# Will this change to a Trainium2 kernel pass its check?

The kernel runs 3 model parts in a row (falcon3, mt5d, qwen306) on the 8 cores of one Trainium2 chip. It is written with Tile and Bass and kept as a source tree under src/, which a build step joins into one file. The check builds it, runs it in the instruction-level simulator with the race detector on, and compares the outputs with a reference. The source before the change passes.

## The change

~~~diff
--- a/src/schedule.py
+++ b/src/schedule.py
@@ -22,8 +22,8 @@
         k.c.load(k)
         load.qkv(k)
         load.wo(k)
+        m_load.memory(k)
         load.gate_up(k, 0)
-        m_load.memory(k)
         k.c.make_rest(k)
         front.run(k, attention.start)
         front.own_x(k)
@@ -70,10 +70,12 @@
     p = k.m
     with Section(k):
         tables(k, LN_EXP)
+        down.product(k, range(6, 13))
+    with Section(k):
+        k.w.hold_sent(p.cv2)
         m_load.first(k)
         k.w.hold_for(k.f.part_in)
         m_load.second(k)
-        down.product(k, range(6, 13))
         qkv.begin(k, reduce.add_up(k, 0, 6, 4, k.V))
         qkv.mask(k)
         down.product(k, (13,))
@@ -86,7 +88,7 @@
     memory.tail(k)
     with Section(k):
         qkv.query(k, "wq", h, 4)
-        warm(k, 7, 16)
+        warm(k, 7, 10)
     with Section(k):
         m_attention.run(k)
         out.add_to_x(k, "wo", 7)
~~~

## Review

The diff alters three places in src/schedule.py: the call m_load.memory moves ahead of load.gate_up, down.product(k, range(6, 13)) now ends the first mt5d Section while k.w.hold_sent(p.cv2) opens a new one ahead of m_load.first, and warm shrinks. What do the lines around these hunks order, and which Sections surround them?

~~~text
$ cat -n src/schedule.py | sed -n '1,80p'
1	from src.common.consts import Consts
2	from src.common.exchange import Exchange
3	from src.common.kernel import Kernel
4	from src.common.lines import Section
5	from src.common.norms import Columns
6	from src.common.warm import warm
7	from src.falcon3 import attention, down, ffn, front, load, plan, reduce, wo
8	from src.mt5d import attention as m_attention, cross, ffn as m_ffn, load as m_load, memory, out, plan as m_plan, qkv, reduce as m_reduce
9	from src.qwen306 import attention as q_attention, cache, ffn as q_ffn, load as q_load, plan as q_plan, qkv as q_qkv
10	LN_EXP, SILU, GELU = "natural_log_exp_and_others", "silu_and_others", "gelu_apprx_tanh_and_others"
11	def tables(k, name):
12	    k.act.preload_act_table_set(name)
13	def falcon3(k):
14	    p = k.f
15	    with Section(k):
16	        tables(k, LN_EXP)
17	        k.rank = k.pe.partition_id()
18	        load.x(k)
19	        k.c.make(k)
20	        load.gain(k)
21	        load.turn_rows(k)
22	        k.c.load(k)
23	        load.qkv(k)
24	        load.wo(k)
25	        load.gate_up(k, 0)
26	        m_load.memory(k)
27	        k.c.make_rest(k)
28	        front.run(k, attention.start)
29	        front.own_x(k)
30	        warm(k, 7, 2)
31	        attention.first(k)
32	        k.section.uses("PVAG", *k.c.all)
33	    attention.send(k, 0)
34	    with Section(k):
35	        attention.second(k)
36	    attention.send(k, 1)
37	    with Section(k):
38	        memory.turn(k)
39	        warm(k, 4, 4)
40	        memory.project(k)
41	    for t in range(2):
42	        with Section(k):
43	            if t == 0:
44	                k.w.hold_sent(p.mix[1])
45	                load.gate_up(k, 1, "gate")
46	            wo.run(k, t)
47	        wo.send(k, t)
48	    with Section(k):
49	        wo.squares(k)
50	        wo.residual(k)
51	        warm(k, 4, 20)
52	    wo.send_squares(k)
53	    wo.send_residual(k)
54	    with Section(k):
55	        ffn.start(k, 0)
56	    with Section(k):
57	        k.w.hold_sent(p.x1g[1])
58	        ffn.start(k, 1)
59	        load.gate_up(k, 1, "up")
60	        for group in (2, 3):
61	            load.gate_up(k, group)
62	        load.down(k)
63	        ffn.finish(k, lambda: tables(k, SILU))
64	        down.first(k)
65	        down.product(k, (4, 5))
66	        k.G.wait(p.down_in[7])
67	    memory.send(k)
68	    down.send(k, 0, 6)
69	def mt5d(k):
70	    p = k.m
71	    with Section(k):
72	        tables(k, LN_EXP)
73	        m_load.first(k)
74	        k.w.hold_for(k.f.part_in)
75	        m_load.second(k)
76	        down.product(k, range(6, 13))
77	        qkv.begin(k, reduce.add_up(k, 0, 6, 4, k.V))
78	        qkv.mask(k)
79	        down.product(k, (13,))
80	        h = p.norm.end(k.bank[5], p.h[:])
~~~

The lines show the Sections before line 80: memory.send and down.send(k, 0, 6) at lines 67-68 precede the first mt5d Section, where loads stand ahead of down.product; the lines after 80 were not shown. The diff adds k.w.hold_sent(p.cv2) behind a split. Where are hold_sent, hold_for, cv2 and part_in defined, and who else uses them?

~~~text
$ grep -rnE 'hold_sent|hold_for|cv2|part_in|def sent|class Section|class Stream' src
src/schedule.py:44:                k.w.hold_sent(p.mix[1])
src/schedule.py:57:        k.w.hold_sent(p.x1g[1])
src/schedule.py:74:        k.w.hold_for(k.f.part_in)
src/schedule.py:98:        k.w.hold_sent(p.v)
src/schedule.py:128:        k.w.hold_sent(k.m.hn)
src/schedule.py:130:        k.w.hold_sent(k.m.next)
src/schedule.py:174:    into = (*f.mix_all, *f.x1_all, f.ssq_all, f.x1_own, f.part_in, m.k_all, *m.v_all, m.ck_all, m.cv_all, m.h_all, m.part_in, m.next_in, q.sum1, q.sum2)
src/common/lines.py:21:class Section:
src/common/stream.py:3:class Stream:
src/common/stream.py:17:    def hold_sent(self, tensor):
src/common/stream.py:21:    def hold_for(self, *tensors):
src/mt5d/reduce.py:7:    k.V.wait(added(k, b, lambda s: p.part_in[:, s, :], 144))
src/mt5d/reduce.py:16:    k.section.uses("P", p.part_in, p.y1T, c.ident)
src/mt5d/plan.py:14:        self.cv2 = X.take("m_cv2", [32, 384], BF16, (F_ATT, F_DOWN))
src/mt5d/plan.py:30:        self.part_in = B.take("m_part_in", [128, 8, 144], BF16, (M_FFN, Q_ATT))
src/mt5d/memory.py:25:    for t, n, dst, bank in ((0, 128, p.cv, 7), (1, 32, p.cv2, 5)):
src/mt5d/memory.py:32:    k.section.uses("VA", p.ck, p.cv, p.cv2, k.bank[5], k.bank[6], k.bank[7])
src/mt5d/memory.py:37:    k.x.gather(k.tail_all[:, :], p.cv2[:], "R p f -> S (R p) f")
src/mt5d/ffn.py:43:    k.x.scatter(p.part_in[:], p.part[:].rearrange("p s i n -> p s (i n)"), "R p S f -> S p R f")
src/falcon3/down.py:37:    k.x.scatter(p.part_in[:, :, 32 * lo:32 * hi], p.part[:, :, 32 * lo:32 * hi], "R p S f -> S p R f", block)
src/falcon3/reduce.py:7:        k.pe.matmul(b[:, 0:n], c.ident[:], p.part_in[:, s, 32 * lo:32 * hi], start=s == 0, stop=False)
src/falcon3/reduce.py:12:    k.section.uses("P", p.part_in, p.x1_own, c.ident)
src/falcon3/plan.py:19:        self.part_in = a.region("E", 0).take("f_part_in", [128, 8, 512], BF16, (F_DOWN, M_SELF))
~~~

The grep placed hold_sent and hold_for at src/common/stream.py lines 17 and 21 and cv2 in src/mt5d/plan.py line 14, sent from src/mt5d/memory.py line 37. What does hold_sent make the weight stream wait on, and on which engine or queue does that wait stand?

~~~text
$ cat -n src/common/stream.py | sed -n '1,60p'
1	from src.common.lines import Counter
2	DEPTH = 4
3	class Stream:
4	    def __init__(self, k):
5	        self.k, self.line = k, k.S
6	        self.slots = [Counter(k, f"w{i}") for i in range(DEPTH)]
7	        self.i = 0
8	    def load(self, tensor, dst, src):
9	        slot = self.slots[self.i % DEPTH]
10	        self.i += 1
11	        self.line.wait((slot, slot.n))
12	        mark = slot.up(self.line.eng.dma_start(out=dst, in_=src), 16)
13	        self.k.section.finish(mark, tensor)
14	        return mark
15	    def hold(self, *marks):
16	        self.line.wait(*marks)
17	    def hold_sent(self, tensor):
18	        sp = self.line.eng
19	        sp.clobber_nop([sp.lower_ap(tensor[:])])
20	        self.k.section.uses("P", tensor)
21	    def hold_for(self, *tensors):
22	        sp = self.line.eng
23	        sp.keepalive_nop([sp.lower_ap(t[:]) for t in tensors])
24	        self.k.section.uses("P", *tensors)
25	class Batch:
26	    def __init__(self, k, name):
27	        self.k, self.count, self.tensors = k, Counter(k, name), {}
28	    def load(self, tensor, dst, src):
29	        self.count.up(self.k.act.dma_start(out=dst, in_=src), 16)
30	        self.tensors[id(tensor)] = tensor
31	    def close(self):
32	        mark = (self.count, self.count.n)
33	        self.k.section.finish(mark, *self.tensors.values())
34	        return mark
~~~

The grep placed class Section at src/common/lines.py line 21, and the diff ends one Section after down.product and opens another. What does closing and opening a Section order between engines, and what does it do with uses?

~~~text
$ cat -n src/common/lines.py | sed -n '1,75p'
1	class Counter:
2	    def __init__(self, k, name):
3	        self.sem, self.n, self.base = k.tc.alloc_semaphore(name), 0, 0
4	        k.counters.append(self)
5	    def up(self, ins, by=1):
6	        ins.then_inc(self.sem, by)
7	        self.n += by
8	        return self, self.n
9	class Line(Counter):
10	    def __init__(self, k, eng, name):
11	        super().__init__(k, name)
12	        self.eng, self.seen, self.name = eng, {}, name
13	    def wait(self, *marks):
14	        for m in marks:
15	            if m is None:
16	                continue
17	            who, n = m
18	            if n > who.base and n > self.seen.get(who, 0):
19	                self.eng.wait_ge(who.sem, n - who.base)
20	                self.seen[who] = n
21	class Section:
22	    def __init__(self, k):
23	        self.k, self.done, self.rest = k, {}, {}
24	    def __enter__(self):
25	        for c in self.k.counters:
26	            c.base = c.n
27	        self.body = self.k.tc.tile_critical(done=self.done)
28	        self.body.__enter__()
29	        self.k.section = self
30	        return self
31	    def finish(self, mark, *tensors):
32	        who, n = mark
33	        self.done.setdefault((who.sem, n - who.base), []).extend(t[:] for t in tensors)
34	    def uses(self, engines, *tensors):
35	        for t in tensors:
36	            self.rest.setdefault(id(t), (t, set()))[1].update(engines)
37	    def __exit__(self, *exc):
38	        if exc[0] is None:
39	            for c in self.k.counters:
40	                if c.n > c.base:
41	                    self.finish((c, c.n))
42	            for t, engines in self.rest.values():
43	                lines = [getattr(self.k, e) for e in engines]
44	                lines = [c for c in lines if c.n > c.base]
45	                assert lines, f"no engine of {engines} has a mark here: {t.name}"
46	                for c in lines:
47	                    self.finish((c, c.n), t)
48	        self.k.section = None
49	        return self.body.__exit__(*exc)
~~~

The diff moves down.product(k, range(6, 13)) ahead of the loads, and the grep placed a scatter into part_in at src/falcon3/down.py line 37. Which tiles, banks and semaphores does down.product read, write and wait on?

~~~text
$ cat -n src/falcon3/down.py | sed -n '1,60p'
1	from src.common.tokens import pairs
2	def move(k, i, b, full):
3	    p = k.f
4	    line, copy = (k.V, k.dve.tensor_copy) if i % 2 else (k.A, k.act.copy)
5	    line.wait(full)
6	    for at, n in ((0, 24), (24, 8)):
7	        src = b[:, 8 * at:8 * at + 8 * n].rearrange("p (s n) -> p s n", s=8)
8	        last = copy(p.part[:, :, 32 * i + at:32 * i + at + n], src)
9	    p.bank_free[i % 4] = line.up(last)
10	def matmul(k, i, j):
11	    p = k.f
12	    k.P.wait(p.hid_in[j], p.down_in[j])
13	    return k.pe.matmul(k.bank[i % 4][:, 0:256], p.down[:, j, pairs(i)], p.hid[:, j, :], start=j == 0, stop=j == 7)
14	def first(k):
15	    p = k.f
16	    k.P.wait(*(p.bank_free[i] for i in range(4)))
17	    for j in range(8):
18	        for i in range(4):
19	            mm = matmul(k, i, j)
20	            if j == 7:
21	                move(k, i, k.bank[i], k.P.up(mm))
22	    k.section.uses("P", p.down)
23	    k.section.uses("VA", p.part)
24	def product(k, tiles):
25	    p = k.f
26	    for i in tiles:
27	        k.P.wait(p.bank_free[i % 4])
28	        for j in range(8):
29	            mm = matmul(k, i, j)
30	        move(k, i, k.bank[i % 4], k.P.up(mm))
31	    k.section.uses("P", p.down, p.hid)
32	    k.section.uses("VA", p.part)
33	    for i in tiles:
34	        k.section.uses("V" if i % 2 else "A", k.bank[i % 4])
35	def send(k, lo, hi, block=False):
36	    p = k.f
37	    k.x.scatter(p.part_in[:, :, 32 * lo:32 * hi], p.part[:, :, 32 * lo:32 * hi], "R p S f -> S p R f", block)
~~~

The three reads showed that hold_sent clobbers the tensor on SP and adds a P use, Section marks restart from base, and down.product(k, range(6, 13)) needs marks of P, V and A. Open hazards are overlap of cv2's bytes with m_load.first, semaphore bases at the new split, and P-bank waits. What do m_load.first, second and memory load, and into which lines?

~~~text
$ grep -rnE . src/mt5d/load.py
1:def plain(k, name, source, pieces=1):
2:    dst = getattr(k.m, name)
3:    src = k.ins["mt5d_" + source].rearrange("(k p) n -> p k n", p=128)
4:    n = dst.shape[1] // pieces
5:    k.m.w_in[name] = [k.w.load(dst, dst[:, n * i:n * i + n], src[:, n * i:n * i + n]) for i in range(pieces)]
6:def paired(k, name, source, pieces=1):
7:    dst = getattr(k.m, name)
8:    src = k.ins["mt5d_" + source].rearrange("(c p m) n -> p c (m n)", p=128, m=2)
9:    rows, n = dst[:].rearrange("p (c m) n -> p c (m n)", m=2), 3 // pieces
10:    k.m.w_in[name] = [k.w.load(dst, rows[:, n * i:n * i + n], src[:, n * i:n * i + n]) for i in range(pieces)]
11:def memory(k):
12:    p, ins = k.m, k.ins
13:    p.w_in["mem"] = [k.w.load(p.mem, p.mem[:, 0, :], ins["mt5d_mem"][0:128, :]),
14:                     k.w.load(p.mem, p.mem[0:32, 1, :], ins["mt5d_mem"][128:160, :])]
15:    paired(k, "wck", "w_ck")
16:    paired(k, "wcv", "w_cv")
17:def first(k):
18:    for n in "kvq":
19:        paired(k, "w" + n, "w_" + n, 3)
20:def second(k):
21:    plain(k, "wo", "w_o", 3)
22:    paired(k, "wcq", "w_cq", 3)
23:def third(k):
24:    plain(k, "wco", "w_co", 3)
25:    paired(k, "gate", "w_gate")
26:    paired(k, "up", "w_up")
27:    plain(k, "down", "w_down")
~~~

The diff names p.cv2, which src/mt5d/plan.py line 14 takes from X with lifetime F_ATT to F_DOWN. In which regions do cv2 and the tiles filled by the first loads lie, and what lifetimes do they have?

~~~text
$ cat -n src/mt5d/plan.py | sed -n '1,60p'
1	from src.common.arena import BF16, F32
2	from src.common.stages import F_ATT, F_DOWN, F_DOWN2, F_FFN, F_FFN2, F_FRONT, M_CO, M_CROSS, M_FFN, M_MID, M_OUT, M_QKV, M_SELF, Q_ATT, Q_QKV
3	class Plan:
4	    def __init__(self, a):
5	        self.w_in = {}
6	        D = a.region("D")
7	        self.mem = D.take("m_mem", [128, 2, 768], BF16, (F_FRONT, F_ATT))
8	        self.memT = D.take("m_memT", [128, 6, 160], BF16, (F_FRONT, F_ATT))
9	        self.wck = D.take("m_wck", [128, 6, 384], BF16, (F_FRONT, F_ATT))
10	        self.wcv = D.take("m_wcv", [128, 6, 384], BF16, (F_FRONT, F_ATT))
11	        X = a.region("X")
12	        self.ck = X.take("m_ck", [128, 3, 160], BF16, (F_ATT, F_DOWN))
13	        self.cv = X.take("m_cv", [128, 384], BF16, (F_ATT, F_DOWN))
14	        self.cv2 = X.take("m_cv2", [32, 384], BF16, (F_ATT, F_DOWN))
15	        D = a.region("D")
16	        self.ck_all = D.take("m_ck_all", [128, 8, 480], BF16, (F_FFN, M_CROSS))
17	        self.cv_all = D.take("m_cv_all", [128, 8, 384], BF16, (F_FFN, M_CROSS))
18	        self.cv_tail = D.take("m_cv_tail", [128, 768], BF16, (F_FFN, M_CROSS))
19	        A = a.region("A")
20	        for n, last in (("wq", M_QKV), ("wk", M_QKV), ("wv", M_QKV), ("wo", M_MID), ("wcq", M_MID)):
21	            setattr(self, n, A.take("m_" + n, [128, 6, 768], BF16, (F_FFN, last)))
22	        B = a.region("B0")
23	        self.wco = B.take("m_wco", [128, 6, 768], BF16, (F_FFN2, M_CO))
24	        self.gate = B.take("m_gate", [128, 6, 256], BF16, (F_FFN2, M_FFN))
25	        self.up = B.take("m_up", [128, 6, 256], BF16, (F_FFN2, M_FFN))
26	        self.down = B.take("m_down", [128, 2, 768], BF16, (F_FFN2, M_FFN))
27	        self.k_all = B.take("m_k_all", [128, 8, 144], BF16, (M_QKV, M_SELF))
28	        self.v_all = [B.take(f"m_v_all{u}", [96, 768], BF16, (M_QKV, M_SELF)) for u in range(2)]
29	        self.h_all = B.take("m_h_all", [128, 8, 144], BF16, (M_CO, M_FFN))
30	        self.part_in = B.take("m_part_in", [128, 8, 144], BF16, (M_FFN, Q_ATT))
31	        self.next_in = B.take("m_next_in", [128, 8, 96], BF16, (M_FFN, Q_QKV))
32	        S = a.region("S", 4, 4)
33	        live = (F_DOWN2, Q_ATT)
34	        self.x = S.take("m_x", [128, 6, 32], F32, live)
35	        self.h = S.take("m_h", [128, 6, 32], BF16, live)
36	        self.hg = S.take("m_hg", [128, 6, 32], F32, live)
37	        self.sq = S.take("m_sq", [128, 6, 32], BF16, live)
38	        self.r = S.take("m_r", [128, 32], F32, live)
39	        self.q = S.take("m_q", [128, 6, 32], BF16, live)
40	        self.mix = S.take("m_mix", [128, 6, 32], BF16, live)
41	        self.mask = S.take("m_mask", [128, 192], F32, live)
42	        self.small = S.take("m_small", [128, 16], F32, live)
43	        S = a.region("S", 13, 8)
44	        self.k = S.take("m_k", [128, 6, 24], BF16, (M_QKV, M_SELF))
45	        self.v = S.take("m_v", [32, 768], BF16, (M_QKV, M_SELF))
46	        self.s = [S.take(f"m_s{i}", [128, 192], F32, (M_SELF, M_SELF)) for i in range(3)]
47	        self.p = [S.take(f"m_p{i}", [128, 192], BF16, (M_SELF, M_SELF)) for i in range(3)]
48	        self.pT = [S.take(f"m_pT{i}", [96, 2, 128], BF16, (M_SELF, M_SELF)) for i in range(3)]
49	        S = a.region("S", 13, 8)
50	        self.cp = [S.take(f"m_cp{i}", [128, 640], BF16, (M_CROSS, M_CROSS)) for i in range(3)]
51	        self.cpT = [S.take(f"m_cpT{i}", [128, 5, 128], BF16, (M_CROSS, M_CROSS)) for i in range(3)]
52	        E = a.region("E", 8, 8)
53	        self.hn = E.take("m_hn", [128, 6, 24], BF16, (M_CO, M_FFN))
54	        self.hid = E.take("m_hid", [128, 2, 192], BF16, (M_FFN, M_FFN))
55	        self.g = [E.take(f"m_g{i}", [128, 192], F32, (M_FFN, M_FFN)) for i in range(2)]
56	        self.part = E.take("m_part", [128, 8, 6, 24], BF16, (M_FFN, Q_ATT))
57	        self.next = E.take("m_next", [128, 6, 16], BF16, (M_FFN, Q_ATT))
58	        self.y1T = E.take("m_y1T", [128, 6, 24], BF16, (M_OUT, Q_ATT))
59	        self.y1r = E.take("m_y1r", [24, 768], BF16, (M_OUT, Q_ATT))
~~~

The plan's X.take and region calls decide where cv2 and part_in are placed, as src/mt5d/plan.py line 14 and src/falcon3/plan.py line 19 indicate. Where are take and region defined?

~~~text
$ grep -rnE 'def take|def region|def clobber|tile_critical|alloc_semaphore|F_DOWN|M_SELF|F_FFN|free_at|release' src
src/qwen306/plan.py:2:from src.common.stages import F_FFN2, M_CO, M_CROSS, M_FFN, M_MID, M_QKV, M_SELF, Q_ATT, Q_FFN, Q_OUT, Q_QKV
src/qwen306/plan.py:7:        self.v_past = B.take("q_v_past", [128, 16, 4, 128], BF16, (F_FFN2 + 1, Q_ATT))
src/qwen306/plan.py:8:        self.k_rows = B.take("q_k_rows", [128, 16, 4, 128], BF16, (F_FFN2 + 1, Q_QKV))
src/qwen306/plan.py:10:        self.kT = C.take("q_kT", [128, 16, 512], BF16, (M_SELF, Q_ATT))
src/qwen306/plan.py:11:        self.gate = C.take("q_gate", [128, 8, 384], BF16, (M_SELF, Q_FFN))
src/qwen306/plan.py:12:        self.up = C.take("q_up", [128, 8, 384], BF16, (M_SELF, Q_FFN))
src/qwen306/plan.py:16:        late = (M_SELF, Q_OUT)
src/qwen306/qkv.py:5:def take_x(k, bank):
src/common/stages.py:1:F_FRONT, F_ATT, F_WO, F_WO2, F_FFN, F_FFN2, F_DOWN, F_DOWN2 = range(8)
src/common/stages.py:2:M_QKV, M_SELF, M_MID, M_CROSS, M_CO, M_FFN, M_OUT = range(8, 15)
src/common/arena.py:26:    def region(self, name, at=0.0, size=None):
src/common/arena.py:35:    def take(self, name, shape, dtype, live):
src/common/lines.py:3:        self.sem, self.n, self.base = k.tc.alloc_semaphore(name), 0, 0
src/common/lines.py:27:        self.body = self.k.tc.tile_critical(done=self.done)
src/mt5d/plan.py:2:from src.common.stages import F_ATT, F_DOWN, F_DOWN2, F_FFN, F_FFN2, F_FRONT, M_CO, M_CROSS, M_FFN, M_MID, M_OUT, M_QKV, M_SELF, Q_ATT, Q_QKV
src/mt5d/plan.py:12:        self.ck = X.take("m_ck", [128, 3, 160], BF16, (F_ATT, F_DOWN))
src/mt5d/plan.py:13:        self.cv = X.take("m_cv", [128, 384], BF16, (F_ATT, F_DOWN))
src/mt5d/plan.py:14:        self.cv2 = X.take("m_cv2", [32, 384], BF16, (F_ATT, F_DOWN))
src/mt5d/plan.py:16:        self.ck_all = D.take("m_ck_all", [128, 8, 480], BF16, (F_FFN, M_CROSS))
src/mt5d/plan.py:17:        self.cv_all = D.take("m_cv_all", [128, 8, 384], BF16, (F_FFN, M_CROSS))
src/mt5d/plan.py:18:        self.cv_tail = D.take("m_cv_tail", [128, 768], BF16, (F_FFN, M_CROSS))
src/mt5d/plan.py:21:            setattr(self, n, A.take("m_" + n, [128, 6, 768], BF16, (F_FFN, last)))
src/mt5d/plan.py:23:        self.wco = B.take("m_wco", [128, 6, 768], BF16, (F_FFN2, M_CO))
src/mt5d/plan.py:24:        self.gate = B.take("m_gate", [128, 6, 256], BF16, (F_FFN2, M_FFN))
src/mt5d/plan.py:25:        self.up = B.take("m_up", [128, 6, 256], BF16, (F_FFN2, M_FFN))
src/mt5d/plan.py:26:        self.down = B.take("m_down", [128, 2, 768], BF16, (F_FFN2, M_FFN))
src/mt5d/plan.py:27:        self.k_all = B.take("m_k_all", [128, 8, 144], BF16, (M_QKV, M_SELF))
src/mt5d/plan.py:28:        self.v_all = [B.take(f"m_v_all{u}", [96, 768], BF16, (M_QKV, M_SELF)) for u in range(2)]
src/mt5d/plan.py:33:        live = (F_DOWN2, Q_ATT)
src/mt5d/plan.py:44:        self.k = S.take("m_k", [128, 6, 24], BF16, (M_QKV, M_SELF))
src/mt5d/plan.py:45:        self.v = S.take("m_v", [32, 768], BF16, (M_QKV, M_SELF))
src/mt5d/plan.py:46:        self.s = [S.take(f"m_s{i}", [128, 192], F32, (M_SELF, M_SELF)) for i in range(3)]
src/mt5d/plan.py:47:        self.p = [S.take(f"m_p{i}", [128, 192], BF16, (M_SELF, M_SELF)) for i in range(3)]
src/mt5d/plan.py:48:        self.pT = [S.take(f"m_pT{i}", [96, 2, 128], BF16, (M_SELF, M_SELF)) for i in range(3)]
src/falcon3/plan.py:2:from src.common.stages import F_ATT, F_DOWN, F_DOWN2, F_FFN, F_FFN2, F_FRONT, F_WO, F_WO2, M_QKV, M_SELF
src/falcon3/plan.py:12:        self.gate, self.up = (a.region(f"B{i}").take(f"f_{n}", [128, 16, 1024], BF16, (F_FRONT, F_FFN)) for i, n in enumerate(("gate", "up")))
src/falcon3/plan.py:16:        self.x1_all = [E.take(f"f_x1_all{t}", [128, 8, 256], BF16, (F_WO, F_FFN2)) for t in range(2)]
src/falcon3/plan.py:17:        self.x1_own = E.take("f_x1_own", [128, 8, 64], BF16, (F_WO2, M_SELF))
src/falcon3/plan.py:18:        self.ssq_all = E.take("f_ssq_all", [8, 256], F32, (F_WO, F_FFN))
src/falcon3/plan.py:19:        self.part_in = a.region("E", 0).take("f_part_in", [128, 8, 512], BF16, (F_DOWN, M_SELF))
(53 lines in all)
~~~

The reads showed the memory tiles in D until F_ATT, wq, wk and wv in A from F_FFN, and cv2 in X until F_DOWN; region and take are defined at src/common/arena.py lines 26 and 35. Open: product 13 reuses bank 1 across the split. How does take place tiles, and may cv2's bytes already belong to another tile?

~~~text
$ cat -n src/common/arena.py | sed -n '1,70p'
1	from concourse import mybir
2	KIB = 1024
3	REGIONS = {"K": 7, "A": 48, "B0": 32, "B1": 32, "C": 32, "D": 15, "E": 18, "S": 21, "X": 2.5}
4	F32, BF16 = mybir.dt.float32, mybir.dt.bfloat16
5	SIZE = {F32: 4, BF16: 2}
6	def row_bytes(shape, dtype):
7	    size = SIZE[dtype]
8	    for n in shape[1:]:
9	        size *= n
10	    return size
11	class Arena:
12	    def __init__(self, nc):
13	        self.nc, self.total = nc, int(sum(REGIONS.values()) * KIB)
14	        self.base = -(-nc._sbuf_addr_for_side(None) // 32) * 32
15	        self.slab = nc.alloc_sbuf_tensor("slab", [128, self.total], mybir.dt.uint8)
16	        self.taken = []
17	        self.bank = [nc.alloc_psum_tensor(f"bank{i}", [128, 512], F32) for i in range(8)]
18	    def place(self, name, shape, dtype, at, live):
19	        end = at + row_bytes(shape, dtype)
20	        assert at % 32 == 0 and end <= self.total, (name, at, end)
21	        for other, lo, hi, span in self.taken:
22	            apart = at >= hi or end <= lo or live[0] > span[1] or span[0] > live[1]
23	            assert apart, f"{name} {at}..{end} {live} meets {other} {lo}..{hi} {span}"
24	        self.taken.append((name, at, end, live))
25	        return self.nc.alloc_sbuf_tensor_at(name, list(shape), dtype, offset=self.base + at)
26	    def region(self, name, at=0.0, size=None):
27	        names = list(REGIONS)
28	        start = int(sum(REGIONS[n] for n in names[:names.index(name)]) * KIB)
29	        end = start + int(REGIONS[name] * KIB)
30	        at = start + int(at * KIB)
31	        return Region(self, at, end if size is None else at + int(size * KIB))
32	class Region:
33	    def __init__(self, arena, at, end):
34	        self.arena, self.at, self.end = arena, at, end
35	    def take(self, name, shape, dtype, live):
36	        t = self.arena.place(name, shape, dtype, self.at, live)
37	        self.at += -(-row_bytes(shape, dtype) // 32) * 32
38	        assert self.at <= self.end, f"{name}: region over by {self.at - self.end}"
39	        return t
~~~

The arena gives fixed addresses and refuses overlapping lifetimes on shared bytes, but those lines did not list X's later tenants. Which plans place tiles in X, A and D, who waits on w_in, and where do the gathers and scatters stand?

~~~text
$ grep -rnE 'region\("[XAD]"|def (gather|scatter|send|issue|warm|turn|add_up|begin)|bank_free|w_in\[|dma_start|remote|S\.wait|k\.S\b' src
src/schedule.py:142:        q_ffn.parts(k, p.wo, p.mix, 2, 2, p.part[0], p.mix_in, p.w_in["wo"])
src/schedule.py:157:        q_ffn.parts(k, p.down, p.hid, 3, 2, p.part[1], hid, p.w_in["down"])
src/qwen306/plan.py:15:        A = a.region("A")
src/qwen306/attention.py:45:        k.P.wait(p.w_in["v_past"][i // 2])
src/qwen306/ffn.py:10:def send(k, dst, src):
src/qwen306/ffn.py:22:    k.P.wait(h, *p.w_in["gate"], *p.w_in["up"])
src/qwen306/ffn.py:43:    k.sp.dma_start(out=k.outs[2][:, :], in_=k.q.y2r[:])
src/qwen306/cache.py:11:            k.P.wait(free.get(bank), p.w_in["k_rows"][b // 2])
src/qwen306/load.py:4:    k.q.w_in[name] = [k.w.load(dst, dst[:].rearrange("p (c m) n -> p c (m n)", m=2), src)]
src/qwen306/load.py:7:    k.q.w_in[name] = [k.w.load(dst, dst[:], k.ins["qwen306_" + source].rearrange("(k p) n -> p k n", p=128))]
src/qwen306/load.py:11:    k.q.w_in[name] = [k.w.load(dst, dst[:, 2 * h:2 * h + 2].rearrange("p b t d -> p b (t d)"), src[:, 2 * h:2 * h + 2, :]) for h in range(8)]
src/qwen306/qkv.py:21:    k.P.wait(h, *p.w_in["wq"], *p.w_in["wk"], *p.w_in["wv"])
src/qwen306/qkv.py:29:def turn(k, full, v_full):
src/common/warm.py:1:def warm(k, bank, count):
src/common/stream.py:5:        self.k, self.line = k, k.S
src/common/stream.py:12:        mark = slot.up(self.line.eng.dma_start(out=dst, in_=src), 16)
src/common/stream.py:29:        self.count.up(self.k.act.dma_start(out=dst, in_=src), 16)
src/common/consts.py:74:    def turn_cols(self, k, bank, free):
src/common/exchange.py:16:    def send(self, dst, src, block, **pattern):
src/common/exchange.py:18:        inc = self.cc.remote_dma_broadcast_einops(dst, src, remote_sem=sem, **pattern)
src/common/exchange.py:20:    def gather(self, dst, src, pattern, block=False):
src/common/exchange.py:22:    def scatter(self, dst, src, pattern, block=False):
src/common/exchange.py:28:            self.cc.remote_dma(slot(rank), src, remote_sem=sem, pid=target.pnc, routing_id=target.rid,
src/common/norms.py:19:    def begin(self, x, gain, after):
src/mt5d/reduce.py:19:def send(k):
src/mt5d/reduce.py:22:    k.sp.dma_start(out=k.outs[1][:, :], in_=k.y1_all[:, :], cond=k.is_first)
src/mt5d/cross.py:27:def turned(k, g, rows, free):
src/mt5d/plan.py:6:        D = a.region("D")
src/mt5d/plan.py:11:        X = a.region("X")
src/mt5d/plan.py:15:        D = a.region("D")
src/mt5d/plan.py:19:        A = a.region("A")
src/mt5d/memory.py:3:def turn(k):
src/mt5d/memory.py:6:    k.P.wait(*p.w_in["mem"])
src/mt5d/memory.py:17:    k.P.wait(*p.memT_in, *p.w_in["wck"], *p.w_in["wcv"])
src/mt5d/memory.py:33:def send(k):
src/mt5d/memory.py:40:    k.sp.dma_start(out=p.cv_tail[:].rearrange("p (a f) -> p a f", a=2), in_=k.tail_all[:, :].rearrange("(a p) f -> p a f", a=2))
src/mt5d/attention.py:25:def turned(k, g, rows):
src/mt5d/ffn.py:6:    k.P.wait(*p.w_in["gate"], *p.w_in["up"], *p.w_in["down"])
src/mt5d/ffn.py:40:def send(k):
src/mt5d/load.py:5:    k.m.w_in[name] = [k.w.load(dst, dst[:, n * i:n * i + n], src[:, n * i:n * i + n]) for i in range(pieces)]
(69 lines in all)
~~~

The result showed src/mt5d/memory.py line 40, an SP transfer out of tail_all behind the gather, and sends in src/common/exchange.py lines 16-28; the list was cut at 39 of 69, so X's tenants and bank_free stay open. Which tiles are placed in X, and do the sends of cv2 and part hold any engine that SP's new hold would wait for?

~~~text
$ grep -rnE '"X"|self\.cc|remote_sem|block=|block\b|inc\.|inc\(|tail_all|down\.send|memory\.send|x\.gather' src
src/schedule.py:67:    memory.send(k)
src/schedule.py:68:    down.send(k, 0, 6)
src/schedule.py:85:    down.send(k, 6, 16)
src/schedule.py:107:    k.x.gather(p.h_all[:], p.hn[:].rearrange("p i n -> p (i n)"), "R p f -> S p R f")
src/schedule.py:175:    k.x = Exchange(k, 22, [t[:] for t in into] + [t[:, :] for t in (k.y0_all, k.y1_all, k.tail_all)])
src/qwen306/ffn.py:11:    k.x.gather(dst[:], src[:], "R p f -> S p R f")
src/common/arena.py:3:REGIONS = {"K": 7, "A": 48, "B0": 32, "B1": 32, "C": 32, "D": 15, "E": 18, "S": 21, "X": 2.5}
src/common/lines.py:6:        ins.then_inc(self.sem, by)
src/common/exchange.py:13:        self.block = k.tc.collective(replica_groups=[list(range(8))], sems=sems, shared_outs=shared)
src/common/exchange.py:14:        self.cc = self.block.__enter__()
src/common/exchange.py:15:        self.free = list(self.cc.sems)
src/common/exchange.py:16:    def send(self, dst, src, block, **pattern):
src/common/exchange.py:18:        inc = self.cc.remote_dma_broadcast_einops(dst, src, remote_sem=sem, **pattern)
src/common/exchange.py:19:        self.cc.wait_inc(sem, inc, acquire=[dst], block_collective=block)
src/common/exchange.py:20:    def gather(self, dst, src, pattern, block=False):
src/common/exchange.py:21:        self.send(dst, src, block, repeat=pattern)
src/common/exchange.py:22:    def scatter(self, dst, src, pattern, block=False):
src/common/exchange.py:23:        self.send(dst, src, block, rearrange=pattern)
src/common/exchange.py:28:            self.cc.remote_dma(slot(rank), src, remote_sem=sem, pid=target.pnc, routing_id=target.rid,
src/common/exchange.py:31:                self.cc.wait_inc(sem, sum(route(arm, r, 0).bit_count() for r in range(8)), acquire=[dst])
src/common/exchange.py:33:        self.block.__exit__(None, None, None)
src/common/kernel.py:24:        self.tail_all = nc.dram_tensor("tail_all", [256, 384], BF16)
src/mt5d/plan.py:11:        X = a.region("X")
src/mt5d/memory.py:35:    k.x.gather(p.ck_all[:], p.ck[:].rearrange("p m n -> p (m n)"), "R p f -> S p R f")
src/mt5d/memory.py:36:    k.x.gather(p.cv_all[:], p.cv[:], "R p f -> S p R f")
src/mt5d/memory.py:37:    k.x.gather(k.tail_all[:, :], p.cv2[:], "R p f -> S (R p) f")
src/mt5d/memory.py:40:    k.sp.dma_start(out=p.cv_tail[:].rearrange("p (a f) -> p a f", a=2), in_=k.tail_all[:, :].rearrange("(a p) f -> p a f", a=2))
src/mt5d/ffn.py:42:    k.x.gather(p.next_in[:], p.next[:].rearrange("p i n -> p (i n)"), "R p f -> S p R f")
src/mt5d/qkv.py:33:    k.x.gather(p.k_all[:], p.k[:].rearrange("p i n -> p (i n)"), "R p f -> S p R f")
src/mt5d/qkv.py:35:        k.x.gather(p.v_all[u][:], p.v[12 * u:12 * u + 12, :], "R p f -> S (R p) f", block=u == 1)
src/falcon3/down.py:35:def send(k, lo, hi, block=False):
src/falcon3/down.py:37:    k.x.scatter(p.part_in[:, :, 32 * lo:32 * hi], p.part[:, :, 32 * lo:32 * hi], "R p S f -> S p R f", block)
src/falcon3/attention.py:57:    k.x.gather(k.f.mix_all[t][:], k.f.mix[t][:], "R p f -> S p R f")
src/falcon3/wo.py:46:    k.x.gather(k.f.x1_all[t][:], k.f.x1g[t][:], "R p f -> S p R f")
src/falcon3/wo.py:48:    k.x.gather(k.f.ssq_all[:], k.f.ssq[:], "R p f -> S (R p) f")
~~~

The list of 35 lines shows X placed in src/mt5d/plan.py alone, so cv2's bytes have no later tenant, and cv2 read by the gather at src/mt5d/memory.py line 37. Engine holding inside the sends was not settled. Does Tile order accesses of bank 1 and part across two critical sections through done, and what does clobber_nop wait on?

~~~text
$ grep -rnE 'tile_critical|clobber_nop|keepalive_nop|critical section|done=' docs
(library or docs, not printed)
~~~

The docs lines point to docs/trainium-docs/programming-models/02-tile.md: the values listed in done= count from the section's entry, with done= the ordering is shared between Tile and the kernel, and clobber_nop names a write that no operand shows; they did not show where each wait sits. Open: cross-section ordering of bank 1 inside Tile, engine holding in the sends, and src/schedule.py after line 80. Does the changed kernel pass?

## Verdict

1. The change queues m_load.memory before gate_up, ends a Section after product tiles 6 to 12, holds SP for cv2 before m_load.first, and shortens a warm run.
2. Load order: Stream.load (src/common/stream.py 8-14) waits for the previous load of its slot in the same Section, and marks carry their counts, so the new order mixes no increments. D's memory tiles keep their arena lifetimes, and src/mt5d/memory.py 6 and 17 pass their load marks to P.wait in a later Section, where Line.wait drops them as at or below base; Stream.load lists the tiles at these marks through Section.finish.
3. Bank 1: tile 13 formerly waited on bank_free[1], set by tile 9. That mark now lies at or below base, so Line.wait (src/common/lines.py 18) drops it. down.product lines 33-34 list bank 1 under V, and Section.__exit__ gives it V's final count in done, which likely makes Tile order tile 13 after that read.
4. part and hid: lines 31-32 list both in the first Section; the early scatter reads columns 0 to 191, and tile 6 begins at 192.
5. cv2: the gather at src/mt5d/memory.py 37 is traced before the hold and reads cv2. By src/mt5d/plan.py lines 11 to 14, X also holds ck and cv, at bytes apart from cv2's. The hold likely delays only SP's loads; the gather needs none of them by the lines read.
6. The weightiest risk is step 3, or a cycle through the hold. Tile's placement of waits and most of src/schedule.py after line 80 remain unread, so these are open, but likely harmless.

Forecast: passes.

## The check

~~~text
tile_stack_falcon3_mt5d_qwen306.py: 41 modules, 1686 lines
Relative error of output 0 in the simulator: 4.502e-03
Relative error of output 1 in the simulator: 7.183e-03
Relative error of output 2 in the simulator: 7.098e-03
1 passed
~~~

## What the pass rests on

The check passed with all three outputs compared, which settles the answer but not the cause. The candidate guard is the bank and part listing at src/falcon3/down.py lines 32-34, which likely carries the order over the new split. In docs/trainium-docs/programming-models/02-tile.md, around lines 118 to 160, what does Tile make wait for a value listed in done?

~~~text
$ cat -n docs/trainium-docs/programming-models/02-tile.md | sed -n '116,182p'
(library or docs, not printed)
~~~

By that page, in a section with done=, Tile makes what comes later and depends on the section's work with a listed tile wait until the listed value is reached, and the kernel has to list a value at which the tile is finished. Which work stands between tile 12 in the first Section and the next writers of banks 0 to 3 after the split?

~~~text
$ cat -n src/schedule.py | sed -n '64,104p'
64	        down.first(k)
65	        down.product(k, (4, 5))
66	        k.G.wait(p.down_in[7])
67	    memory.send(k)
68	    down.send(k, 0, 6)
69	def mt5d(k):
70	    p = k.m
71	    with Section(k):
72	        tables(k, LN_EXP)
73	        down.product(k, range(6, 13))
74	    with Section(k):
75	        k.w.hold_sent(p.cv2)
76	        m_load.first(k)
77	        k.w.hold_for(k.f.part_in)
78	        m_load.second(k)
79	        qkv.begin(k, reduce.add_up(k, 0, 6, 4, k.V))
80	        qkv.mask(k)
81	        down.product(k, (13,))
82	        h = p.norm.end(k.bank[5], p.h[:])
83	        down.product(k, (14, 15))
84	        qkv.keys_values(k, h)
85	        k.section.uses("P", p.h)
86	    qkv.send(k)
87	    down.send(k, 6, 16)
88	    memory.tail(k)
89	    with Section(k):
90	        qkv.query(k, "wq", h, 4)
91	        warm(k, 7, 10)
92	    with Section(k):
93	        m_attention.run(k)
94	        out.add_to_x(k, "wo", 7)
95	        p.norm.begin(p.x[:], "mt5d_g_c", p.x_in)
96	        h = p.norm.end(k.bank[0], p.h[:], (2, 3))
97	        warm(k, 2, 4)
98	        qkv.query(k, "wcq", h, 1)
99	    with Section(k):
100	        k.w.hold_sent(p.v)
101	        m_load.third(k)
102	        q_load.keys(k)
103	        q_load.front(k)
104	        cross.run(k)
~~~

The schedule call to qkv.begin and qkv.mask stands ahead of tile 13 in the second Section, as lines 79 to 81 of the listing above show. Does P wait there for a mark of V before tile 13, which would order bank 1 without the listing?

~~~text
$ cat -n src/mt5d/qkv.py | sed -n '1,40p'
1	from src.common.kernel import ALU
2	from src.common.products import columns, plain
3	def begin(k, y0):
4	    p = k.m
5	    src = k.f.y0T[:, 0:6, :]
6	    p.norm.begin(src, "mt5d_g_a", y0)
7	    k.G.wait(y0)
8	    p.x_in = k.G.up(k.pool.tensor_copy(p.x[:], src))
9	    k.section.uses("AVG", k.f.y0T, p.x)
10	def mask(k):
11	    c = k.c
12	    k.dve.tensor_scalar(k.m.mask[:], c.key_at[:], c.core[:, 0:1], -1.0e30, ALU.is_gt, ALU.mult)
13	    k.section.uses("V", k.m.mask, c.key_at, c.core)
14	def keys_values(k, h):
15	    p = k.m
16	    k.P.wait(h, *p.w_in["wk"])
17	    full = columns(k, k.bank[6], p.wk, p.h, 6, 6, 32, plain)
18	    k.A.wait(full)
19	    free = [k.A.up(k.act.copy(p.k[:], k.bank[6][:, 0:192].rearrange("p (i n) -> p i n", i=6)[:, :, 0:24]))]
20	    for bank, lo, hi, line, copy in ((7, 0, 512, k.V, k.dve.tensor_copy), (5, 512, 768, k.A, k.act.copy)):
21	        b = k.bank[bank]
22	        k.P.wait(*p.w_in["wv"])
23	        for j in range(6):
24	            mm = k.pe.matmul(b[0:32, 0:hi - lo], p.h[:, j, :], p.wv[:, j, lo:hi], start=j == 0, stop=j == 5)
25	        line.wait(k.P.up(mm))
26	        free.append(line.up(copy(p.v[:, lo:hi], b[0:32, 0:hi - lo])))
27	    k.section.uses("P", p.h, p.wk, p.wv)
28	    k.section.finish(free[0], p.k)
29	    k.section.uses("VA", p.v, k.bank[5], k.bank[6], k.bank[7])
30	    return free
31	def send(k):
32	    p = k.m
33	    k.x.gather(p.k_all[:], p.k[:].rearrange("p i n -> p (i n)"), "R p f -> S p R f")
34	    for u in range(2):
35	        k.x.gather(p.v_all[u][:], p.v[12 * u:12 * u + 12, :], "R p f -> S (R p) f", block=u == 1)
36	def query(k, name, h, bank):
37	    p = k.m
38	    w = getattr(p, name)
39	    k.P.wait(h, *p.w_in[name])
40	    k.A.wait(columns(k, k.bank[bank], w, p.h, 6, 6, 32, plain))
~~~

In qkv.begin line 6 hands y0 to norm.begin and line 7 waits for it on G, and no line there puts a wait on P; norm.begin itself is not yet read. Does norm.begin put a P wait for V or A ahead of tile 13, or does P first wait in norm.end?

~~~text
$ cat -n src/common/norms.py | sed -n '1,55p'
1	from src.common.kernel import ACT, ALU
2	from src.common.warm import warm
3	def rsqrt(k, out, total, dim, after):
4	    k.A.wait(after)
5	    k.A.wait(k.A.up(k.act.activation(out, total, ACT.Ln, bias=k.c.eps[0:out.shape[0], :], scale=1.0 / dim)))
6	    return k.A.up(k.act.activation(out, out, ACT.Exp, scale=-0.5))
7	def across(k, out, col, diag, bank, t, after):
8	    c = k.c
9	    k.V.wait(after)
10	    d = k.V.up(k.dve.tensor_scalar(diag[:, t, :], c.ident_f[:], col, None, ALU.mult))
11	    k.P.wait(d)
12	    mm = k.P.up(k.pe.matmul(bank[:, 0:128], c.ones_f[:], diag[:, t, :], start=True, stop=True))
13	    k.A.wait(mm)
14	    return k.A.up(k.act.copy(out, bank[:, 0:128]))
15	class Columns:
16	    def __init__(self, k, tiles, tokens, dim, sq, gained, factor):
17	        self.k, self.tiles, self.tokens, self.dim = k, tiles, tokens, dim
18	        self.sq, self.gained, self.factor, self.read = sq, gained, factor, None
19	    def begin(self, x, gain, after):
20	        k = self.k
21	        k.A.wait(after, self.read)
22	        self.squares = k.A.up(k.act.activation(self.sq[:], x, ACT.Square))
23	        k.V.wait(after)
24	        r = self.tiles // 2
25	        wide = k.c.col(gain).unsqueeze(3).to_broadcast([128, r, 2, self.tokens])
26	        split = "p (r m) n -> p r m n"
27	        self.ready = k.V.up(k.dve.tensor_tensor(self.gained[:].rearrange(split, m=2), x.rearrange(split, m=2), wide, ALU.mult))
28	    def end(self, bank, out, warming=None):
29	        k, n = self.k, self.tokens
30	        if warming:
31	            warm(k, *warming)
32	        k.P.wait(self.squares)
33	        for i in range(self.tiles):
34	            mm = k.pe.matmul(bank[:, 0:n], k.c.ones[:], self.sq[:, i, :], start=i == 0, stop=i == self.tiles - 1)
35	        self.read = k.P.up(mm)
36	        factor = rsqrt(k, self.factor[:], bank[:, 0:n], self.dim, self.read)
37	        m = out.shape[2]
38	        k.V.wait(factor, self.ready)
39	        k.section.uses("P", self.sq, k.c.ones)
40	        k.section.uses("V", self.gained, self.factor, k.c.cols)
41	        k.section.uses("A", bank, k.c.eps)
42	        wide = self.factor[:, 0:m].unsqueeze(1).to_broadcast([128, self.tiles, m])
43	        return k.V.up(k.dve.tensor_tensor(out, self.gained[:, :, 0:m], wide, ALU.mult))
~~~

In the second Section reduce.add_up(k, 0, 6, 4, k.V) also stands ahead of tile 13, at line 79. Does add_up make P wait for a V mark, which would already order tile 13's write behind tile 9's read of bank 1?

~~~text
$ cat -n src/falcon3/reduce.py | sed -n '1,30p'
1	from src.common.arena import BF16
2	def add_up(k, lo, hi, bank, line):
3	    p, c = k.f, k.c
4	    n = 32 * (hi - lo)
5	    b = k.bank[bank]
6	    for s in range(8):
7	        k.pe.matmul(b[:, 0:n], c.ident[:], p.part_in[:, s, 32 * lo:32 * hi], start=s == 0, stop=False)
8	    x1 = p.x1_own[:].rearrange("p r f -> p (r f)")
9	    mm = k.pe.matmul(b[:, 0:n], c.ident[:], x1[:, 32 * lo:32 * hi], start=False, stop=True)
10	    line.wait(k.P.up(mm))
11	    copy = k.act.copy if line is k.A else k.dve.tensor_copy
12	    k.section.uses("P", p.part_in, p.x1_own, c.ident)
13	    k.section.uses("VA", p.y0T, b)
14	    return line.up(copy(p.y0T[:, lo:hi, :], b[:, 0:n].rearrange("p (i n) -> p i n", n=32)))
15	def rows(k, banks, after):
16	    p, c = k.f, k.c
17	    k.P.wait(*after)
18	    for h in range(2):
19	        b = k.bank[banks[h]].bitcast(BF16)
20	        for j in range(8):
21	            full = k.pe.transpose(b[0:32, 128 * j:128 * j + 128], p.y0T[:, 8 * h + j, :], c.ident[:])
22	        src = b[0:32, 0:1024].rearrange("p (c m n) -> p c m n", c=4, m=2)
23	        dst = p.y0r[:, 1024 * h:1024 * h + 1024].rearrange("p (c n m) -> p c m n", c=4, m=2)
24	        line, copy = (k.A, k.act.copy) if h else (k.V, k.dve.tensor_copy)
25	        line.wait(k.P.up(full))
26	        line.up(copy(dst, src))
27	    k.section.uses("P", p.y0T, c.ident)
28	    k.section.uses("VA", p.y0r, k.bank[banks[0]], k.bank[banks[1]])
29	def send(k):
30	    k.x.to_first(k.y0_all[:, :], lambda r: k.y0_all[32 * r:32 * r + 32, :], k.f.y0r[:])
~~~

By these lines norm.begin waits on A and V, P first waits for squares in norm.end, and add_up makes V wait for P. No P wait for V was found ahead of tile 13 in these lines. What does the check report if bank 1 is listed for tile 9 under P in place of V?

The split puts tile 9 and tile 13, which share bank 1, in two Sections. P.wait on bank_free[1] is dropped for tile 13, since the mark lies at or below base. What still orders tile 13's matmul behind V's copies of tile 9 is the listing of bank 1 under V in down.product, line 34. Listed under P, bank 1 counts as finished once the matmuls are done, so P may overwrite it with no order behind V's read, and the race detector should report RaceCondition on bank 1.

~~~diff
--- a/src/falcon3/down.py
+++ b/src/falcon3/down.py
@@ -31,7 +31,7 @@
     k.section.uses("P", p.down, p.hid)
     k.section.uses("VA", p.part)
     for i in tiles:
-        k.section.uses("V" if i % 2 else "A", k.bank[i % 4])
+        k.section.uses("P" if i == 9 else "V" if i % 2 else "A", k.bank[i % 4])
 def send(k, lo, hi, block=False):
     p = k.f
     k.x.scatter(p.part_in[:, :, 32 * lo:32 * hi], p.part[:, :, 32 * lo:32 * hi], "R p S f -> S p R f", block)
~~~

The build should go through, and the run should end with PsumBankConflict on bank1, between P's matmul of tile 13 (src/falcon3/down.py line 13) and V's copy of tile 9 (line 8).

~~~text
tile_stack_falcon3_mt5d_qwen306.py: 41 modules, 1686 lines
E   concourse.bass_interp.WorkerRaceCondition: Worker process crashed during simulation: 1 (exit code 1), 2 (exit code 1), 5 (exit code 1), 6 (exit code 1), 8 (exit code 1)
E   Worker 1 raised bass_rust.PsumBankConflict: PSUM bank conflict (core 0): PE WRITE(bank1) and the earlier DVE READ(bank1) both use PSUM bank 1, partitions 0-31, and nothing orders them: the earlier instruction is DVE instruction #74 and engine PE is only synchronized with DVE instructions through #72. Two engines may not access one 2048-byte PSUM bank within the same 32-partition quadrant at the same time, reads included and whether or not their bytes overlap (here partitions 0-127 on DVE and 0-127 on PE): the bank is one single-ported RAM per partition and the hardware does not arbitrate. On trn2 the NEFF runs to completion and NRT reports TRAINIUM_NC_ERROR_TYPE_PSUM_COLLISION (NRT_EXEC_COMPLETED_WITH_ERR, code 1004), a colliding read can return corrupted data and a colliding Activation or DVE write is mostly dropped; measured for every pairing of a PE write, an Activation read or write and a DVE read or write in one block, clean across quadrants and across banks. Order the two with a semaphore wait, or put them on different banks. (neuron-cc's scheduler fences such pairs, in a p
E   Prior Instruction I-1659 : DVE TensorCopy out=[dt.bfloat16@timed_kernel/f_part_124_set+312:[[4096, 128], [512, 8], [1, 8]]] in=[dt.float32@bank1_set+192:[[512, 128], [1, 64]]]  update:S[dve]++1 layer=timed_kernel
E   Current Instruction I-1747 :  PE Matmult out=[dt.float32@bank1_set:[[512, 128], [1, 256]]] in=[dt.bfloat16@timed_kernel/f_hid_158_set:[[2048, 128], [1, 256]], dt.bfloat16@timed_kernel/f_down_116_set+1537:[[16384, 128], [2, 128]]] start_tensor_calc=True stop_tensor_calc=False tile_size=(128, 128) tile_position=(0, 0)  layer=timed_kernel
E   Prior READ AP: PhysicalAccessPattern(ap=[[512, 128], [1, 64]], offset=192, dtype=dt.float32, dynamic_ap_info=None, memref='bank1', memsetref='bank1_set', shape_register=None, bass_ap=None)
E   Current WRITE AP: PhysicalAccessPattern(ap=[[512, 128], [1, 256]], offset=0, dtype=dt.float32, dynamic_ap_info=None, memref='bank1', memsetref='bank1_set', shape_register=None, bass_ap=None)
E   Prior Instruction Traceback:
E     File "test_sim_stack_falcon3_mt5d_qwen306.py", line 1161, in test_tile_stack_falcon3_mt5d_qwen306
E       _rtest()
E     File "test_sim_stack_falcon3_mt5d_qwen306.py", line 867, in test_tile_stack_falcon3_mt5d_qwen306
E       _ret = tile_stack_falcon3_mt5d_qwen306_kernel(tc, ins, outs)
E     File "src/main.py:6, in tile_stack_falcon3_mt5d_qwen306_kernel
E       schedule__run(tc, ins, outs)
E     File "src/schedule.py:180, in schedule__run
E       schedule__mt5d(k)
E     File "src/schedule.py:73, in schedule__mt5d
E       falcon3_down__product(k, range(6, 13))
E     File "src/falcon3/down.py:30, in falcon3_down__product
E       falcon3_down__move(k, i, k.bank[i % 4], k.P.up(mm))
E     File "src/falcon3/down.py:8, in falcon3_down__move
E       last = copy(p.part[:, :, 32 * i + at:32 * i + at + n], src)
E   Current Instruction Traceback:
E     File "test_sim_stack_falcon3_mt5d_qwen306.py", line 1161, in test_tile_stack_falcon3_mt5d_qwen306
E       _rtest()
E     File "test_sim_stack_falcon3_mt5d_qwen306.py", line 867, in test_tile_stack_falcon3_mt5d_qwen306
E       _ret = tile_stack_falcon3_mt5d_qwen306_kernel(tc, ins, outs)
E     File "src/main.py:6, in tile_stack_falcon3_mt5d_qwen306_kernel
E       schedule__run(tc, ins, outs)
E     File "src/schedule.py:180, in schedule__run
E       schedule__mt5d(k)
E     File "src/schedule.py:81, in schedule__mt5d
E       falcon3_down__product(k, (13,))
E     File "src/falcon3/down.py:29, in falcon3_down__product
E       mm = falcon3_down__matmul(k, i, j)
E     File "src/falcon3/down.py:13, in falcon3_down__matmul
E       return k.pe.matmul(k.bank[i % 4][:, 0:256], p.down[:, j, common_tokens__pairs(i)], p.hid[:, j, :], start=j == 0, stop=j == 7)
E   (The other workers' errors are in this exception's `raised`, and on stderr.)
1 failed
~~~

## Why

The split puts product tiles 9 and 13, which share bank 1, into separate Sections. Line.wait in src/common/lines.py then drops tile 13's wait on bank_free[1], since tile 9's mark is not above the new base. down.product in src/falcon3/down.py lists bank 1 under V, and Section.__exit__ enters it in done at V's final count. With only tile 9's listing moved to P, the check failed: worker 1 raised PsumBankConflict, with PE's write for tile 13 not ordered behind DVE's read for tile 9. No run isolates the cv2 hold, the load order or the shorter warm. Tile 13's write to bank 1 held with the bank_free[1] wait inside one Section, or with tile 9's bank 1 listed under V across two, and failed across two with it listed under P.

Read before the verdict: src/schedule.py:1-80, src/common/stream.py:1-60, src/common/lines.py:1-75, src/falcon3/down.py:1-60, src/mt5d/plan.py:1-60, src/common/arena.py:1-70.
